# Will this change to a Trainium2 kernel pass its check?

The kernel runs 3 model parts in a row (switch, bloom560, glmedge) on the 8 cores of one Trainium2 chip. It is written with Tile and Bass and kept as a source tree under src/, which a build step joins into one file. The check builds it, runs it in the instruction-level simulator with the race detector on, and compares the outputs with a reference. The source before the change passes.

## The change

~~~diff
--- a/src/bloom560/outproj.py
+++ b/src/bloom560/outproj.py
@@ -1,6 +1,7 @@
 from src.bloom560.config import EPS, KT
 from src.common.arena import BF
 from src.common.kernel import ACTF, ALU
+from src.common.warm import warm
 HALVES = ((0, 512), (512, 1024))
 def row_bias(k, i, lo, start=False):
     return k.nc.tensor.matmul(k.a.ps[:, lo : lo + 512], k.a.ones[0:1, :], k.a.brow2[0:1, i, lo : lo + 512], start=start, stop=False, skip_group_check=True)
@@ -18,6 +19,7 @@
     return ticks
 def norm(k, ticks):
     nc, a, pe, v, s, dve, act = k.nc, k.a, k.pe, k.nc.vector, k.nc.scalar, k.dve, k.act
+    warm(k, 3, 12)
     for i, (lo, hi) in enumerate(HALVES):
         pe.wait(v, ticks[i])
         last = v.bn_stats(out=a.st2[:, i, :], in_=a.ps[:, lo:hi])
--- a/src/common/constants.py
+++ b/src/common/constants.py
@@ -19,9 +19,9 @@
 def build(k):
     a, g, pool = k.a, k.nc.gpsimd, k.pool
     def ramp(tile, fill, compare, pattern, base=0, step=1):
-        g.affine_select(out=tile[:], in_=tile[:], pattern=pattern, compare_op=compare, fill=fill, base=base, channel_multiplier=step)
+        return g.affine_select(out=tile[:], in_=tile[:], pattern=pattern, compare_op=compare, fill=fill, base=base, channel_multiplier=step)
     pool.wait(g, pool(g.memset(a.ident[:], 0.0)))
-    ramp(a.ident, 1.0, ALU.not_equal, [[-1, 128]])
+    ident = pool(ramp(a.ident, 1.0, ALU.not_equal, [[-1, 128]]))
     for tile in (a.flip, a.future, a.below, a.blocks, a.zeros):
         g.memset(tile[:], 0.0)
     early = pool(g.memset(a.ones[:], 1.0))
@@ -36,7 +36,7 @@
     pool.wait(g, pool(g.iota(a.counti[:, 0:32], pattern=[[16, 2], [1, 16]], base=0, channel_multiplier=0)))
     pool.wait(g, pool(g.tensor_copy(a.pos16[:].rearrange("p a j -> p (a j)"), a.counti[:, 0:32])))
     late = pool(g.iota(a.counti[:, 0:1], pattern=[[0, 1]], base=0, channel_multiplier=1))
-    return early, late
+    return ident, early, late
 def build_rows(k, late):
     a, v, dve = k.a, k.nc.vector, k.dve
     k.pool.wait(v, late)
--- a/src/switch/sections.py
+++ b/src/switch/sections.py
@@ -15,7 +15,7 @@
         pool=constants.ALL + " gx2 bx2 wext2 r1 r1h r1l v1 mix1 qa1 qb1",
     ):
         nc.scalar.preload_act_table_set(LN_EXP)
-        early, late = constants.build(k)
+        ident, _, late = constants.build(k)
         ones = k.pool(nc.gpsimd.memset(a.v1[:, :, :, 64:65], 1.0))
         for tile in (a.qa1, a.qb1, a.mix1):
             zeros = k.pool(nc.gpsimd.memset(tile[:], 0.0))
@@ -36,8 +36,7 @@
         bloom_load.load_vectors(k)
         columns.load_turned(k)
         bloom_load.load_out_projection(k)
-        k.pool.wait(nc.tensor, early)
-        warm(k, 0, 4)
+        k.pool.wait(nc.tensor, ident)
         ready, last = {}, {}
         for i in range(4):
             front.turn(k, got_x, ready, i)
~~~

## Review

The diff moves a warm call: it adds warm(k, 3, 12) in norm of src/bloom560/outproj.py and drops warm(k, 0, 4) in src/switch/sections.py. Which lines define warm, and which other lines of src/ call it or import it?

~~~text
$ grep -rnE warm src
src/bloom560/sections.py:4:from src.common.warm import warm
src/bloom560/sections.py:16:        warm(k, 6, 6)
src/bloom560/sections.py:33:        warm(k, 3, 16)
src/bloom560/sections.py:45:        warm(k, 2, 12)
src/bloom560/attention.py:4:from src.common.warm import warm
src/bloom560/attention.py:51:        warm(k, out[:, 0:512], 2)
src/bloom560/attention.py:70:            warm(k, 4 + s % 2, 2)
src/bloom560/attention.py:139:    idle = lambda: warm(k, 7, 1)
src/switch/sections.py:6:from src.common.warm import warm
src/switch/sections.py:40:        warm(k, 0, 4)
src/switch/sections.py:76:        warm(k, 6, 8)
src/switch/sections.py:91:        warm(k, 5, 12)
src/common/warm.py:1:def warm(k, bank, n):
src/glmedge/sections.py:2:from src.common.warm import warm
src/glmedge/sections.py:12:        warm(k, 3, 12)
src/glmedge/sections.py:17:        warm(k, 3, 12)
~~~

The grep showed warm defined at src/common/warm.py:1 and called at three places in src/switch/sections.py, three in src/bloom560/sections.py, three in src/bloom560/attention.py and two in src/glmedge/sections.py. Which operands does warm read, which PSUM bytes does it write, and does it wait on anything?

~~~text
$ cat -n src/common/warm.py | sed -n '1,30p'
1	def warm(k, bank, n):
2	    out = k.a.bank(bank) if isinstance(bank, int) else bank
3	    for _ in range(n):
4	        k.nc.tensor.matmul(out, k.a.zeros[:, 0:128], k.a.zeros[:], start=True, stop=True)
~~~

Those lines showed warm multiplying a.zeros by a.zeros into the given bank with start=True, with no wait inside. The diff shows zeros memset before early and after ident. In src/switch/sections.py, where the wait changes from early to ident, what does the tensor engine run next, and which constants does it need?

~~~text
$ cat -n src/switch/sections.py | sed -n '1,80p'
1	from src.bloom560 import load as bloom_load
2	from src.bloom560 import prepare
3	from src.common import columns, constants
4	from src.common.norm import LN_EXP
5	from src.common.order import finished, section
6	from src.common.warm import warm
7	from src.switch import attention, experts, front, load, outproj, qkv, route
8	def attend(k):
9	    nc, a = k.nc, k.a
10	    with section(
11	        k, "switch_attention",
12	        pe="ps ident zeros x1all h1t r1h r1l w_qkv qa1 qb1 k1 p1 pt1 v1 nat1 flip",
13	        act="ps x1all junk_s r1 rb1 h1t w_qkv w_raw ga1f v1 s1 negm1 p1 pt1",
14	        dve="ps ga1 gm1 ga1f gm1f x1all junk_v r1 rb1 h1t w_qkv w_raw k1 qa1 qb1 row16 same16 count counti bias_a bias_b s1 negm1 pt1 rec1 nat1 mix1",
15	        pool=constants.ALL + " gx2 bx2 wext2 r1 r1h r1l v1 mix1 qa1 qb1",
16	    ):
17	        nc.scalar.preload_act_table_set(LN_EXP)
18	        early, late = constants.build(k)
19	        ones = k.pool(nc.gpsimd.memset(a.v1[:, :, :, 64:65], 1.0))
20	        for tile in (a.qa1, a.qb1, a.mix1):
21	            zeros = k.pool(nc.gpsimd.memset(tile[:], 0.0))
22	        left_out = prepare.zero(k)
23	        got_x = front.load_x(k, 0)
24	        got_c = columns.direct(k, a.ga1, "switch_g_a", 6)
25	        got_w = qkv.load_w(k, (1, 0))
26	        got_x |= front.load_x(k, 1)
27	        got_w |= qkv.load_w(k, (2,))
28	        k.find_index()
29	        route.load_gates(k)
30	        got_b = load.load_bias(k)
31	        got_m = columns.direct(k, a.gm1, "switch_g_m", 6)
32	        load.load_out_projection(k)
33	        load.load_own_tokens(k)
34	        load.load_expert(k)
35	        bloom_load.load_qkv(k, left_out)
36	        bloom_load.load_vectors(k)
37	        columns.load_turned(k)
38	        bloom_load.load_out_projection(k)
39	        k.pool.wait(nc.tensor, early)
40	        warm(k, 0, 4)
41	        ready, last = {}, {}
42	        for i in range(4):
43	            front.turn(k, got_x, ready, i)
44	            front.square(k, got_x, i, last)
45	        nc.vector.wait_ge(*got_c)
46	        gain = k.dve(nc.vector.tensor_copy(a.ga1f[:], a.ga1[:]))
47	        folded = qkv.fold_gain(k, got_w, gain, (0, 1))
48	        squared = dict(last)
49	        for i in range(4, 8):
50	            front.turn(k, got_x, ready, i)
51	            if i == 4:
52	                rb0, r0 = front.rstd(k, 0, squared)
53	            front.square(k, got_x, i, last)
54	        k.pool.wait(nc.vector, zeros)
55	        qkv.project_qk(k, 0, ready, folded, rb0)
56	        rb1, r1 = front.rstd(k, 1, last)
57	        folded_v = qkv.fold_gain(k, got_w, gain, (2,))
58	        qkv.project_qk(k, 1, ready, folded, rb1)
59	        queries = qkv.query_b(k)
60	        v0 = qkv.project_v(k, 0, folded_v, r0, ones, ready[6])
61	        v1 = qkv.project_v(k, 1, folded_v, r1, ones, ready[7])
62	        ready = [(k.dve, queries), (k.act, v1), (k.pool, late)]
63	        attention.attention(k, {"ready": ready, "zeros": zeros, "bias": got_b})
64	        nc.vector.wait_ge(*got_m)
65	        k.dve(nc.vector.tensor_copy(a.gm1f[:], a.gm1[:]))
66	        constants.build_rows(k, late)
67	def dispatch(k):
68	    a = k.a
69	    with section(
70	        k, "switch_dispatch",
71	        pe="ps ident selg compact xo got1 wo1 sel h1 rhl zeros below mown mexp ones mall blocks nrowb",
72	        act="ps junk_s rr",
73	        dve="ps gown gownf mown rank sel pos16 selg gall mall mine mexp nrow nrowb cnt ncmax flag row16 val compact count comb expand h1 rr rhl",
74	    ):
75	        route.sender(k)
76	        warm(k, 6, 8)
77	        outproj.select(k, outproj.project(k))
78	        finished(k, k.act, "sent")
79	        finished(k, k.dve, "sent")
80	        route.turn(k, route.receiver(k))
~~~

The diff also changes norm in src/bloom560/outproj.py, which now warms bank 3 before its loop. What lies around norm, and which bytes of a.ps does it read?

~~~text
$ cat -n src/bloom560/outproj.py | sed -n '1,60p'
1	from src.bloom560.config import EPS, KT
2	from src.common.arena import BF
3	from src.common.kernel import ACTF, ALU
4	HALVES = ((0, 512), (512, 1024))
5	def row_bias(k, i, lo, start=False):
6	    return k.nc.tensor.matmul(k.a.ps[:, lo : lo + 512], k.a.ones[0:1, :], k.a.brow2[0:1, i, lo : lo + 512], start=start, stop=False, skip_group_check=True)
7	def project(k):
8	    nc, a = k.nc, k.a
9	    for lo, _ in HALVES:
10	        row_bias(k, 0, lo, start=True)
11	    for lo, hi, at in ((0, 512, 0), (512, 768, 512), (768, 1024, 0)):
12	        nc.tensor.matmul(a.ps[:, lo:hi], a.ident[:], a.y0b[:, at : at + hi - lo], start=False, stop=False, skip_group_check=True)
13	    ticks = []
14	    for lo, hi in HALVES:
15	        for r in range(8):
16	            last = nc.tensor.matmul(a.ps[:, lo:hi], a.got2[:, r, :], a.wo2[:, r, lo:hi], start=False, stop=r == 7, skip_group_check=True)
17	        ticks.append(k.pe(last))
18	    return ticks
19	def norm(k, ticks):
20	    nc, a, pe, v, s, dve, act = k.nc, k.a, k.pe, k.nc.vector, k.nc.scalar, k.dve, k.act
21	    for i, (lo, hi) in enumerate(HALVES):
22	        pe.wait(v, ticks[i])
23	        last = v.bn_stats(out=a.st2[:, i, :], in_=a.ps[:, lo:hi])
24	    dve.wait(v, dve(last))
25	    dve.wait(s, dve(v.bn_aggr(out=a.mv2[:], in_=a.st2[:, 0:2, :])))
26	    act.wait(s, act(s.activation(a.mv2[:, 1:2], a.mv2[:, 1:2], ACTF.Ln, bias=EPS)))
27	    rstd = act(s.activation(a.mv2[:, 1:2], a.mv2[:, 1:2], ACTF.Exp, scale=-0.5))
28	    act.wait(v, rstd)
29	    shift = dve(v.scalar_tensor_tensor(a.shift2[:], a.mv2[:, 0:1], -1.0, a.mv2[:, 1:2], op0=ALU.mult, op1=ALU.mult))
30	    first = dve(v.tensor_scalar(a.z3[:, 0:512], a.ps[:, 0:512], a.mv2[:, 0:1], a.mv2[:, 1:2], op0=ALU.subtract, op1=ALU.mult))
31	    dve.wait(s, shift)
32	    second = act(s.activation(a.z3[:, 512:1024], a.ps[:, 512:1024], ACTF.Identity, bias=a.shift2[:], scale=a.mv2[:, 1:2]))
33	    dve.wait(nc.tensor, first)
34	    act.wait(nc.tensor, second)
35	    ready = {}
36	    for odd, bank, eng in ((0, 2, v), (1, 7, s)):
37	        zt = a.bank(bank, dtype=BF)
38	        for t in range(odd, KT, 2):
39	            last = nc.tensor.transpose(zt[:, 64 * (t - odd) : 64 * (t - odd) + 128], a.z3[:, t::KT], a.ident[:])
40	        pe.wait(eng, pe(last))
41	        for t in range(odd, KT, 2):
42	            tile, out, g, b = zt[:, 64 * (t - odd) : 64 * (t - odd) + 128], a.h3t[:, t, :], a.gm2f[:, t : t + 1], a.bm2f[:, t : t + 1]
43	            if odd:
44	                ready[t] = act, act(s.activation(out, tile, ACTF.Identity, bias=b, scale=g))
45	            else:
46	                ready[t] = dve, dve(v.tensor_scalar(out, tile, g, b, op0=ALU.mult, op1=ALU.add))
47	    return ready
~~~

In src/switch/sections.py lines 42 to 63 the calls run through front.turn, qkv.project_qk, query_b and project_v to attention, which is given late. In outproj.py norm reads a.ps[:, 0:1024] and warm writes bank 3. Hazards: a constant other than ident read by the tensor engine before late; bank 0 or 3 shared with live data; zeros undeclared or overwritten. What do turn, square and rstd read?

~~~text
$ cat -n src/switch/front.py | sed -n '1,60p'
1	from src.common.arena import BF
2	from src.common.kernel import ACTF, ALU
3	from src.common.norm import mean_square
4	from src.switch.config import D, EPS, KT
5	ON_ACT = (1, 3, 4, 5, 7)
6	def load_x(k, half):
7	    x, got = k.ins["switch_x"][512 * half : 512 * half + 512, :].rearrange("(p i) f -> p i f", i=4), {}
8	    for i in (0, 2):
9	        ticket = k.stream.load(k.a.x1all, k.a.x1all[:, 4 * half + i : 4 * half + i + 2, :], x[:, i : i + 2, :])
10	        got |= {4 * half + i: ticket, 4 * half + i + 1: ticket}
11	    return got
12	def turn(k, got, ready, i):
13	    nc, a, pe = k.nc, k.a, k.pe
14	    nc.tensor.wait_ge(*got[i])
15	    if i >= 4:
16	        ready[i - 4][0].wait(nc.tensor, ready[i - 4][1])
17	    turned = a.bank(4 + i % 4, dtype=BF)[:, 0:D]
18	    for t in range(KT):
19	        last = nc.tensor.transpose(turned[:, 128 * t : 128 * t + 128], a.x1all[:, i, t::KT], a.ident[:])
20	    tick = pe(last)
21	    eng, c, copy = (nc.scalar, k.act, nc.scalar.copy) if i in ON_ACT else (nc.vector, k.dve, nc.vector.tensor_copy)
22	    pe.wait(eng, tick)
23	    ready[i] = c, c(copy(a.h1t[:, :, 128 * i : 128 * i + 128], turned.rearrange("p (k t) -> p k t", k=KT)))
24	def square(k, got, i, last):
25	    nc, a = k.nc, k.a
26	    eng, c, junk = (nc.scalar, k.act, a.junk_s) if i % 2 else (nc.vector, k.dve, a.junk_v)
27	    eng.wait_ge(*got[i])
28	    c.wait(eng, last.get(c, 0))
29	    last[c] = c(mean_square(nc, eng, junk[:], a.x1all[:, i, :], D, a.r1[:, i : i + 1]))
30	def rstd(k, half, last):
31	    nc, a, s, g, act, pool = k.nc, k.a, k.nc.scalar, k.nc.gpsimd, k.act, k.pool
32	    cols = slice(4 * half, 4 * half + 4)
33	    k.dve.wait(s, last[k.dve])
34	    act.wait(s, last[act])
35	    act.wait(s, act(s.activation(a.r1[:, cols], a.r1[:, cols], ACTF.Ln, bias=EPS)))
36	    r1 = act(s.activation(a.r1[:, cols], a.r1[:, cols], ACTF.Exp, scale=-0.5))
37	    act.wait(g, r1)
38	    pool.wait(g, pool(g.tensor_copy(a.r1h[:, cols], a.r1[:, cols])))
39	    terms = pool(g.tensor_tensor(a.r1l[:, cols], a.r1[:, cols], a.r1h[:, cols], op=ALU.subtract))
40	    pool.wait(nc.tensor, terms)
41	    for i in range(4):
42	        for term in (a.r1h, a.r1l):
43	            row = term[:, 4 * half + i : 4 * half + i + 1].broadcast_to([128, 128])
44	            last = nc.tensor.matmul(a.bank(half)[:, 128 * i : 128 * i + 128], row, a.ident[:], start=term is a.r1h, stop=term is a.r1l)
45	    k.pe.wait(s, k.pe(last))
46	    return act(s.copy(a.rb1[:, 512 * half : 512 * half + 512], a.bank(half))), r1
~~~

The hazards stand as named: ident alone before late, bank 3 in norm, and zeros in the section of norm. src/bloom560/sections.py was shown by the warm grep to call warm(k, 3, 16) at line 33 and warm(k, 2, 12) at line 45. Which section calls norm, does it list zeros and ps for the tensor engine, and what precedes and follows it?

~~~text
$ cat -n src/bloom560/sections.py | sed -n '1,60p'
1	from src.bloom560 import attention, front, load, mlp, outproj, prepare
2	from src.common.norm import LN_EXP
3	from src.common.order import finished, section
4	from src.common.warm import warm
5	from src.glmedge import front as glm_front
6	from src.glmedge import load as glm_load
7	from src.glmedge import mlp as glm_mlp
8	from src.switch import combine
9	def begin(k):
10	    with section(
11	        k, "bloom_norm",
12	        pe="ps comb back_in ident z2 zeros",
13	        act="ps y0b mv2 z2t",
14	        dve="y0b st2 mv2 z2 qa2 qb2 ka2 kb2 v2",
15	    ):
16	        warm(k, 6, 6)
17	        front.norm(k, *combine.combine(k))
18	        finished(k, k.dve, "z2t", "ps")
19	        prepare.pad(k)
20	def attend(k):
21	    with section(
22	        k, "bloom_attention",
23	        pe="ps ident wqkv2 zall2_0 zall2_1 vt2 qa2 qb2 ka2 kb2 cc2 future pt2 v2 nat2 zeros",
24	        act="ps bias2 qa2 ka2 qb2 vt2 v2 slr2 pt2 mix2",
25	        dve="ps bias2 qb2 kb2 alibi2 negm2 slr2 cc2 rec2 nat2",
26	        pool="strip3",
27	    ):
28	        glm_front.constants(k)
29	        def loads():
30	            load.load_up(k, (2, 7))
31	            load.load_row_biases(k)
32	            load.load_down(k, range(5))
33	        warm(k, 3, 16)
34	        attention.attention(k, loads)
35	def feed(k):
36	    nc = k.nc
37	    with section(
38	        k, "bloom_mlp",
39	        pe="ps zeros ones brow2 ident y0b got2 wo2 z3 h3t hid2 y1b " + " ".join(f"wd2_{i}" for i in range(8)),
40	        act="ps mv2 shift2 z3 h3t gm2f bm2f hid2 cols r3",
41	        dve="st2 mv2 shift2 z3 h3t gm2f bm2f junk3 r3 strip3 own3 g3 g3f w3u",
42	    ):
43	        late = load.load_down(k, (5, 6, 7))
44	        gain = glm_load.load_gain(k)
45	        warm(k, 2, 12)
46	        ticks = outproj.project(k)
47	        k.pe.wait(nc.sync, ticks[1])
48	        loaded = glm_load.load_gate_up(k) | {"g": gain}
49	        ready = outproj.norm(k, ticks)
50	        glm_front.own_rows(k)
51	        gelu = mlp.up(k, ready)
52	        finished(k, k.pe, *(f"wu2_{i}" for i in range(8)))
53	        k.pe.wait(nc.sync, k.pe.n)
54	        glm_load.load_down(k)
55	        nc.scalar.preload_act_table_set(LN_EXP)
56	        glm_mlp.fold(k, loaded, "gate", range(8))
57	        glm_mlp.fold(k, loaded, "up", range(4))
58	        done = mlp.down(k, gelu, late)
59	        glm_front.scale(k, *glm_front.round_rows(k, done))
60	        finished(k, k.dve, "z4", "ps", "w3g")
~~~

bloom_mlp lists zeros and ps for the tensor engine; at line 47 nc.sync waits for ticks[1], then load_gate_up runs, ahead of norm and its new warm. Through terms, rstd orders the tensor engine behind all Pool work of constants.build. New hazard: a load released by ticks[1] may overwrite zeros. Where are zeros, w3g, w3u and the banks placed?

~~~text
$ grep -rnE 'zeros|w3g|w3u|def bank|"ps"' src
src/bloom560/sections.py:12:        pe="ps comb back_in ident z2 zeros",
src/bloom560/sections.py:18:        finished(k, k.dve, "z2t", "ps")
src/bloom560/sections.py:23:        pe="ps ident wqkv2 zall2_0 zall2_1 vt2 qa2 qb2 ka2 kb2 cc2 future pt2 v2 nat2 zeros",
src/bloom560/sections.py:39:        pe="ps zeros ones brow2 ident y0b got2 wo2 z3 h3t hid2 y1b " + " ".join(f"wd2_{i}" for i in range(8)),
src/bloom560/sections.py:41:        dve="st2 mv2 shift2 z3 h3t gm2f bm2f junk3 r3 strip3 own3 g3 g3f w3u",
src/bloom560/sections.py:60:        finished(k, k.dve, "z4", "ps", "w3g")
src/bloom560/load.py:3:def load_qkv(k, zeros):
src/bloom560/load.py:5:    k.pool.wait(k.nc.sync, zeros)
src/switch/experts.py:37:def down(k, hid, zeros):
src/switch/experts.py:39:    k.pool.wait(nc.tensor, zeros)
src/switch/sections.py:12:        pe="ps ident zeros x1all h1t r1h r1l w_qkv qa1 qb1 k1 p1 pt1 v1 nat1 flip",
src/switch/sections.py:21:            zeros = k.pool(nc.gpsimd.memset(tile[:], 0.0))
src/switch/sections.py:54:        k.pool.wait(nc.vector, zeros)
src/switch/sections.py:63:        attention.attention(k, {"ready": ready, "zeros": zeros, "bias": got_b})
src/switch/sections.py:71:        pe="ps ident selg compact xo got1 wo1 sel h1 rhl zeros below mown mexp ones mall blocks nrowb",
src/switch/sections.py:85:        pe="ps sent_in compact hc w_e_gate w_e_up hid1 w_e_down expand eo zeros ident vrows wraw2 ba2 wext2 bx2",
src/switch/attention.py:84:    u.k.pool.wait(nc.vector, ticks["zeros"])
src/common/warm.py:4:        k.nc.tensor.matmul(out, k.a.zeros[:, 0:128], k.a.zeros[:], start=True, stop=True)
src/common/arena.py:25:        self.ps = nc.alloc_psum_tensor("ps", [128, 4096], F32)
src/common/arena.py:26:    def bank(self, b, n=1, dtype=F32):
src/common/constants.py:15:    ("zeros", [512], BF),
src/common/constants.py:18:ALL = "ident flip future below blocks ones zeros count pos16 row16 counti"
src/common/constants.py:25:    for tile in (a.flip, a.future, a.below, a.blocks, a.zeros):
src/glmedge/sections.py:7:        pe="ps w3g w3u x4n x4 own3 y1b hid3 wd3 zeros ident",
src/glmedge/sections.py:16:    with section(k, "glm_sum", pe="ps same16 parts3 zeros", act="ps y2b", dve="ps y2b"):
src/glmedge/mlp.py:13:    w = a.w3g if name == "gate" else a.w3u
src/glmedge/mlp.py:33:        for i, w in enumerate((a.w3g, a.w3u)):
src/glmedge/plan.py:3:    **stack(WO2, ("w3g", [2, 8, 768], BF), ("w3u", [2, 8, 768], BF), end=A0 + 22_016),
src/glmedge/load.py:6:    for name, tile in (("gate", a.w3g), ("up", a.w3u)):
~~~

The new warm in norm writes bank 3 after project, and norm uses banks 2 and 7 for its transposes. src/bloom560/sections.py line 51 runs mlp.up after norm and line 58 runs mlp.down. Do these write bank 3 on the tensor engine with a fresh start, and does any earlier reader of bank 3 remain open?

~~~text
$ cat -n src/bloom560/mlp.py | sed -n '1,50p'
1	from src.bloom560.config import FT, KT
2	from src.bloom560.outproj import HALVES, row_bias
3	from src.common.columns import turned
4	from src.common.kernel import ACTF
5	def up(k, ready):
6	    nc, a, pe, act, s = k.nc, k.a, k.pe, k.act, k.nc.scalar
7	    ticks = []
8	    for g in range(FT // 4):
9	        bank = a.bank(3 + g % 4)
10	        if g >= 4:
11	            act.wait(nc.tensor, ticks[g - 4])
12	        for m in range(4 * g, 4 * g + 4):
13	            for t in range(KT):
14	                if g == 0:
15	                    ready[t][0].wait(nc.tensor, ready[t][1])
16	                w = getattr(a, f"wu2_{t}")
17	                last = nc.tensor.matmul(bank[:, 128 * (m % 4) : 128 * (m % 4) + 128], w[:, 128 * m : 128 * m + 128], a.h3t[:, t, :], start=t == 0, stop=t == KT - 1)
18	        pe.wait(s, pe(last))
19	        for m in range(4 * g, 4 * g + 4):
20	            last = s.activation(a.hid2[:, m, :], bank[:, 128 * (m % 4) : 128 * (m % 4) + 128], ACTF.Gelu_apprx_tanh, bias=turned(a, "bloom560_b_up", m))
21	        ticks.append(act(last))
22	    return ticks
23	def down(k, ticks, late):
24	    nc, a = k.nc, k.a
25	    done = []
26	    for lo, hi in HALVES:
27	        row_bias(k, 1, lo)
28	        for m in range(FT):
29	            k.act.wait(nc.tensor, ticks[m // 4])
30	            if lo == 0 and m % 4 == 0 and m // 4 in late:
31	                nc.tensor.wait_ge(*late[m // 4])
32	            w = getattr(a, f"wd2_{m // 4}")
33	            last = nc.tensor.matmul(a.ps[:, lo:hi], a.hid2[:, m, :], w[:, m % 4, lo:hi], start=False, stop=m == FT - 1, skip_group_check=True)
34	        done.append(k.pe(last))
35	    return done
~~~

mlp.up starts each bank 3 block with start=True, after the warm, on the same engine; mlp.down uses only a.ps HALVES. glmedge/plan.py line 3 stacks w3g and w3u from WO2 up to A0 + 22_016. Still open: does that span hold zeros, and where do A0, WO2, wo2 and the constants lie?

~~~text
$ grep -rnE '\bA0\b|WO2\b|CONST|def stack|TILES|wo2", \[|got2", \[|constants\.|plan\.' src
src/main.py:27:    arena = Arena(tc, constants.PLAN, switch_plan.PLAN, switch_plan.ROUTE, switch_plan.FALLBACK, bloom_plan.PLAN, glm_plan.PLAN)
src/bloom560/plan.py:1:from src.common.arena import A0, BF, F32, W0, WD2, WO2, WQ2, WU2, stack
src/bloom560/plan.py:5:    **stack(WO2, ("wo2", [8, 1024], BF)),
src/bloom560/plan.py:6:    **stack(WQ2, ("wraw2", [3, 6, 128], BF), ("wqkv2", [6, 3, 128], BF), end=A0),
src/bloom560/plan.py:10:        A0,
src/bloom560/plan.py:12:        ("vt2", [1024], BF), ("v2", [8, 130], BF), ("pt2", [4, 512], BF), ("nat2", [4, 64], BF), end=A0 + 22_016,
src/bloom560/plan.py:14:    **stack(A0 + 22_016, ("zall2_0", [8, 6, 64], BF), ("zall2_1", [8, 6, 64], BF), ("mix2", [8, 128], BF), ("got2", [8, 128], BF)),
src/bloom560/plan.py:15:    **stack(A0 + 22_016, ("hid2", [32, 128], BF), ("h3t", [8, 128], BF), ("z3", [1024], BF)),
src/bloom560/plan.py:16:    **stack(A0 + 38_944, ("y1b", [1024], BF), ("brow2", [2, 1024], BF), end=A0 + 45_088),
src/bloom560/plan.py:18:        A0 + 47_136,
src/bloom560/plan.py:21:        ("cc2", [2, 8, 2], BF), ("rec2", [8], F32), ("bias2", [4], F32), ("st2", [4, 6], F32), ("mv2", [2], F32), ("shift2", [1], F32), end=A0 + 48_160,
src/switch/sections.py:15:        pool=constants.ALL + " gx2 bx2 wext2 r1 r1h r1l v1 mix1 qa1 qb1",
src/switch/sections.py:18:        early, late = constants.build(k)
src/switch/sections.py:66:        constants.build_rows(k, late)
src/switch/plan.py:1:from src.common.arena import A0, BF, F32, I32, WD2, WU2, stack
src/switch/plan.py:10:    **stack(A0, ("x1all", [8, 768], BF), ("h1t", [6, 1024], BF)),
src/switch/plan.py:12:    **stack(A0, ("s1", [2, 1024], F32), ("p1", [2, 1024], BF), ("pt1", [2, 1024], BF), ("nat1", [4, 64], BF)),
src/switch/plan.py:13:    **stack(A0 + 24_576, ("qa1", [1024], BF), ("k1", [1024], BF), ("v1", [8, 2, 65], BF), ("qb1", [512], BF), ("mix1", [8, 128], BF), ("got1", [8, 128], BF)),
src/switch/plan.py:15:        A0 + 35_872,
src/switch/plan.py:21:        A0,
src/switch/plan.py:23:        ("back", [2, 768], BF), ("relu1", [2, SLOTS], F32), end=A0 + 22_016,
src/switch/plan.py:26:        A0 + 48_160,
src/switch/plan.py:27:        ("r1", [8], F32), ("r1h", [8], BF), ("r1l", [8], BF), ("negm1", [12], F32), ("rec1", [4], F32), ("rr", [8], F32), ("rhl", [2], BF), end=A0 + 48_640,
src/switch/plan.py:31:    A0 + 18_912,
src/switch/plan.py:33:    ("fhid", [128], BF), ("fgate", [1], F32), ("fterm", [2, 768], BF), end=A0 + 35_872,
src/common/arena.py:6:WD2, WU2, WO2, WQ2 = 0, 65_536, 131_072, 147_456
src/common/arena.py:7:A0 = 158_208
src/common/arena.py:21:            for name, (offset, free, dtype) in plan.items():
src/common/arena.py:29:def stack(base, *items, end=BYTES):
src/glmedge/plan.py:1:from src.common.arena import A0, BF, F32, WO2, WU2, stack
src/glmedge/plan.py:3:    **stack(WO2, ("w3g", [2, 8, 768], BF), ("w3u", [2, 8, 768], BF), end=A0 + 22_016),
src/glmedge/plan.py:5:    **stack(A0 + 22_016, ("part3", [2048], BF), ("parts3", [2048], BF)),
src/glmedge/plan.py:6:    **stack(A0 + 22_016, ("z4", [1024], BF)),
src/glmedge/plan.py:8:    **stack(A0 + 30_208, ("hid3", [6, 128], BF), ("gate3", [768], F32), ("x4", [8, 128], BF), ("junk3", [512], BF), end=A0 + 38_400),
src/glmedge/plan.py:9:    **stack(A0 + 45_088, ("x4n", [1024], BF)),
src/glmedge/plan.py:11:        A0 + 38_400,
src/glmedge/plan.py:13:        end=A0 + 38_944,
src/glmedge/plan.py:15:    **stack(A0 + 48_160, ("strip3", [240], BF)),
~~~

src/bloom560/sections.py wraps norm in a section, and src/bloom560/mlp.py gave no reader of bank 3 before the warm. Any such reader would lie in an earlier section; the one before it in that file, bloom_attention, names ps in lines 23 to 25 for the tensor, scalar and vector engines. How does section in src/common/order.py order ps and zeros at its entry?

~~~text
$ cat -n src/common/order.py | sed -n '1,60p'
1	from contextlib import contextmanager
2	class Counter:
3	    def __init__(self, tc, name, engine):
4	        self.sem, self.engine, self.n = tc.alloc_semaphore(name), engine, 0
5	        self.seen = {}
6	    def __call__(self, ins, by=1):
7	        ins.then_inc(self.sem, by)
8	        self.n += by
9	        return self.n
10	    def wait(self, engine, tick):
11	        if tick > self.seen.get(engine, 0):
12	            engine.wait_ge(self.sem, tick)
13	            self.seen[engine] = tick
14	    def reset(self):
15	        self.n, self.seen = 0, {}
16	def finished(k, counter, *names):
17	    k.early.setdefault((counter.sem, counter.n), []).extend(getattr(k.a, x)[:] for x in names)
18	@contextmanager
19	def section(k, name, **uses):
20	    counters = dict(pe=k.pe, act=k.act, dve=k.dve, pool=k.pool)
21	    for c in counters.values():
22	        c.reset()
23	    k.stream.reset()
24	    k.early, done = {}, {}
25	    with k.tc.tile_critical(name=name, done=done):
26	        yield
27	        for which, names in uses.items():
28	            c = counters[which]
29	            assert c.n, (name, which)
30	            done.setdefault((c.sem, c.n), []).extend(getattr(k.a, x)[:] for x in names.split())
31	        for key, tensors in (*k.early.items(), *k.stream.done.items()):
32	            done.setdefault(key, []).extend(tensors)
~~~

The plan lines bound w3g and w3u from WO2 = 131_072 to A0 + 22_016 with A0 = 158_208. order.py lists tiles per engine at its last counted tick. Not shown: where zeros lie, and what tile_critical does with a listed tile such as zeros that the tensor engine no longer reads in switch_attention. Where does constants.PLAN place zeros, and in what order does build write?

~~~text
$ cat -n src/common/constants.py | sed -n '1,60p'
1	from src.common.arena import BF, C0, F32, stack
2	from src.common.columns import NT
3	from src.common.kernel import ALU
4	PLAN = stack(
5	    C0,
6	    ("vrows", [128], BF),
7	    ("cols", [NT], F32),
8	    ("ga1", [6], BF), ("gm1", [6], BF), ("ga1f", [6], F32), ("gm1f", [6], F32),
9	    ("ident", [128], BF),
10	    ("flip", [128], BF),
11	    ("future", [128], BF),
12	    ("below", [128], BF),
13	    ("blocks", [128], BF),
14	    ("ones", [128], BF),
15	    ("zeros", [512], BF),
16	    ("same16", [16], BF),
17	)
18	ALL = "ident flip future below blocks ones zeros count pos16 row16 counti"
19	def build(k):
20	    a, g, pool = k.a, k.nc.gpsimd, k.pool
21	    def ramp(tile, fill, compare, pattern, base=0, step=1):
22	        g.affine_select(out=tile[:], in_=tile[:], pattern=pattern, compare_op=compare, fill=fill, base=base, channel_multiplier=step)
23	    pool.wait(g, pool(g.memset(a.ident[:], 0.0)))
24	    ramp(a.ident, 1.0, ALU.not_equal, [[-1, 128]])
25	    for tile in (a.flip, a.future, a.below, a.blocks, a.zeros):
26	        g.memset(tile[:], 0.0)
27	    early = pool(g.memset(a.ones[:], 1.0))
28	    pool.wait(g, early)
29	    ramp(a.flip, 1.0, ALU.not_equal, [[1, 128]], base=-127)
30	    ramp(a.future, -1.0e30, ALU.is_ge, [[1, 128]], step=-1)
31	    ramp(a.below, 1.0, ALU.is_ge, [[-1, 128]])
32	    ramp(a.blocks, 0.0625, ALU.is_ge, [[-16, 8], [0, 16]])
33	    g.iota(a.counti[:, 0:192], pattern=[[1, 192]], base=0, channel_multiplier=0)
34	    pool.wait(g, pool(g.iota(a.counti[:, 192:256], pattern=[[1, 64]], base=128, channel_multiplier=0)))
35	    pool.wait(g, pool(g.tensor_copy(a.count[:], a.counti[:])))
36	    pool.wait(g, pool(g.iota(a.counti[:, 0:32], pattern=[[16, 2], [1, 16]], base=0, channel_multiplier=0)))
37	    pool.wait(g, pool(g.tensor_copy(a.pos16[:].rearrange("p a j -> p (a j)"), a.counti[:, 0:32])))
38	    late = pool(g.iota(a.counti[:, 0:1], pattern=[[0, 1]], base=0, channel_multiplier=1))
39	    return early, late
40	def build_rows(k, late):
41	    a, v, dve = k.a, k.nc.vector, k.dve
42	    k.pool.wait(v, late)
43	    dve.wait(v, dve(v.tensor_scalar(a.counti[:, 0:1], a.counti[:, 0:1], 15, None, op0=ALU.bitwise_and)))
44	    dve.wait(v, dve(v.tensor_copy(a.row16[:, 0:1], a.counti[:, 0:1])))
45	    v.tensor_scalar(a.same16[:], a.count[:, 0:16], a.row16[:, 0:1], None, op0=ALU.is_equal)
46	    return dve(v.tensor_scalar(a.row16[:, 1:2], a.row16[:, 0:1], 16.0, None, op0=ALU.add))
~~~

The plan lines gave w3g and w3u a span ending at A0 + 22_016, and src/common/order.py line 25 passes done to tile_critical. Where in lib/concourse is tile_critical defined?

~~~text
$ grep -rnE 'tile_critical|done\b' lib/concourse
(library or docs, not printed)
~~~

The last lines showed zeros stacked from C0 in constants.PLAN, and build still making Pool wait for early before ramping flip; the lib grep pointed to lib/concourse/tile_rust.pyi:849 for tile_critical, unread. So the numeric value of C0 and the treatment of a listed but untouched zeros remain open. Does the changed kernel pass the check?

## Verdict

1. The change lets the tensor engine start switch_attention after ident instead of early, drops four warm matmuls on bank 0, and adds twelve on bank 3 in norm.
2. Ident: constants.py:23 orders the memset before the ramp, and the new tick follows that ramp. front.py:12-23 needs ident and x1all. Before rstd's matmuls, front.py:40 waits for terms, a Pool tick issued after build; sections.py:62 still passes late to attention. Flip still follows early at constants.py:28.
3. Bank 0: rstd writes all 512 columns with its own start (front.py:41-44) before project_qk, so losing the warm leaves nothing unwritten there.
4. Bank 3: norm uses banks 0, 1, 2 and 7. mlp.up runs later on the same engine and starts each bank 3 block afresh (mlp.py:9-17). Readers in bloom_attention are listed under ps at its end (order.py:27-30); the entry wait in tile_critical was not read, so this likely holds.
5. The heaviest risk is zeros being overwritten by load_gate_up, released at bloom560/sections.py:47. w3g and w3u end at A0 + 22_016, while zeros lie in the constants stack at C0. The value of C0 was not read; glmedge sections still list zeros, so overlap is unlikely.
6. Open: zeros stays listed for the tensor engine in switch_attention though no warm remains there; likely harmless. No added wait can block.

Forecast: passes.

## The check

~~~text
tile_stack_switch_bloom560_glmedge.py: 39 modules, 1580 lines
Relative error of output 0 in the simulator: 4.050e-03
Relative error of output 1 in the simulator: 6.750e-03
Relative error of output 2 in the simulator: 8.000e-03
1 passed
~~~

## What the pass rests on

The changed kernel passed with relative errors 4.050e-03, 6.750e-03 and 8.000e-03. Before the first transposes of front.turn, the tensor engine waits for ident at the new line and, inside turn at src/switch/front.py:14, for got_x from k.stream.load at line 9. Which engine issues the stream's loads, and can Pool order reach the tensor engine through got_x?

~~~text
$ grep -rnE 'stream|class Stream|dma_start|def load\(' src/common
src/common/stream.py:2:class Stream:
src/common/stream.py:9:    def load(self, tensor, out, in_):
src/common/stream.py:15:        self.queue.dma_start(out=out, in_=in_).then_inc(sem, 16)
src/common/order.py:23:    k.stream.reset()
src/common/order.py:31:        for key, tensors in (*k.early.items(), *k.stream.done.items()):
src/common/columns.py:9:    return k.stream.load(tile, tile[0:rows, 0:n], vec[first : first + rows * n].rearrange("(p c) -> p c", c=n))
src/common/columns.py:12:    return [k.stream.load(rows, rows[AT[name] : AT[name] + n, :], k.ins[name][:].rearrange("(c p) -> c p", p=128)) for name, n in TURNED]
src/common/exchange.py:17:    with tc.collective(replica_groups=CORES, shared_outs=[every], sems=1, stream=part.tensor.name) as cc:
src/common/exchange.py:33:    sync.dma_start(out=rows[:, :, 0, :], in_=tile[:])
src/common/exchange.py:37:            sync.dma_start(out=rows[b, :, 1:, :], in_=part)
src/common/exchange.py:41:    k.nc.sync.dma_start(out=out[0:16, :], in_=tile[0:16, :])
src/common/exchange.py:43:    on_rank0(k, lambda: k.nc.sync.dma_start(out=out[16:, :], in_=every[16:, :]))
src/common/kernel.py:4:from src.common.stream import Stream
src/common/kernel.py:13:        self.stream = Stream(tc)
~~~

In src/switch/sections.py the wait is now on ident. Which lines of src/switch name ident or wait on the Pool counter, so that the reader that loses its order can be named exactly?

~~~text
$ grep -rnE 'ident|pool\.wait' src/switch
src/switch/experts.py:39:    k.pool.wait(nc.tensor, zeros)
src/switch/fallback.py:11:        nc.tensor.transpose(turned[:, 128 * t : 128 * t + 128], a.fh[:, t::KT], a.ident[:])
src/switch/fallback.py:39:            nc.tensor.matmul(a.ps[:, lo:hi], a.ident[:], a.fterm[:, i, lo:hi], start=False, stop=i == 1, skip_group_check=True)
src/switch/sections.py:12:        pe="ps ident zeros x1all h1t r1h r1l w_qkv qa1 qb1 k1 p1 pt1 v1 nat1 flip",
src/switch/sections.py:18:        ident, _, late = constants.build(k)
src/switch/sections.py:39:        k.pool.wait(nc.tensor, ident)
src/switch/sections.py:53:        k.pool.wait(nc.vector, zeros)
src/switch/sections.py:70:        pe="ps ident selg compact xo got1 wo1 sel h1 rhl zeros below mown mexp ones mall blocks nrowb",
src/switch/sections.py:84:        pe="ps sent_in compact hc w_e_gate w_e_up hid1 w_e_down expand eo zeros ident vrows wraw2 ba2 wext2 bx2",
src/switch/route.py:60:        nc.tensor.transpose(bank[:, 128 * h : 128 * h + 128], a.selg[:, h, :], a.ident[:])
src/switch/route.py:62:            last = nc.tensor.transpose(bank[:, 256 + 256 * s + 128 * h : 384 + 256 * s + 128 * h], a.compact[:, h, 128 * s : 128 * s + 128], a.ident[:])
src/switch/front.py:19:        last = nc.tensor.transpose(turned[:, 128 * t : 128 * t + 128], a.x1all[:, i, t::KT], a.ident[:])
src/switch/front.py:38:    pool.wait(g, pool(g.tensor_copy(a.r1h[:, cols], a.r1[:, cols])))
src/switch/front.py:40:    pool.wait(nc.tensor, terms)
src/switch/front.py:44:            last = nc.tensor.matmul(a.bank(half)[:, 128 * i : 128 * i + 128], row, a.ident[:], start=term is a.r1h, stop=term is a.r1l)
src/switch/outproj.py:10:        nc.tensor.matmul(a.ps[:, lo:hi], a.ident[:], a.xo[:, lo:hi], start=True, stop=False)
src/switch/attention.py:41:            last = nc.tensor.transpose(a.bank(4 + n % 2, dtype=BF)[:, 128 * j : 128 * j + 128], keys, a.ident[:])
src/switch/attention.py:84:    u.k.pool.wait(nc.vector, ticks["zeros"])
src/switch/qkv.py:55:    k.pool.wait(s, ones)
~~~

The greps showed that src/common/stream.py:15 issues the load on self.queue, but not which engine that is. The tensor engine's first ident reader in src/switch/front.py is the transpose at line 19. Which engine is self.queue, and does the stream's semaphore carry any order from Pool?

~~~text
$ cat -n src/common/stream.py | sed -n '1,30p'
1	RING = 16
2	class Stream:
3	    def __init__(self, tc):
4	        self.queue = tc.nc.sync
5	        self.ring = [tc.alloc_semaphore(f"load{i}") for i in range(RING)]
6	        self.next, self.counts, self.done = 0, [0] * RING, {}
7	    def reset(self):
8	        self.counts, self.done = [0] * RING, {}
9	    def load(self, tensor, out, in_):
10	        i = self.next
11	        self.next = (i + 1) % RING
12	        sem = self.ring[i]
13	        if self.counts[i]:
14	            self.queue.wait_ge(sem, self.counts[i])
15	        self.queue.dma_start(out=out, in_=in_).then_inc(sem, 16)
16	        self.counts[i] += 16
17	        self.done.setdefault((sem, self.counts[i]), []).append(tensor[:])
18	        return sem, self.counts[i]
19	def landed(engine, *tickets):
20	    for sem, count in tickets:
21	        engine.wait_ge(sem, count)
~~~

src/common/stream.py:4 answers that the stream issues on nc.sync with its own ring semaphores, so those lines show no Pool tick reaching the tensor engine through got_x. Does the check still pass when the tensor engine no longer waits for ident ahead of the first transposes in front.turn?

The wait at src/switch/sections.py:39 orders the ident memset and ramp on Pool (src/common/constants.py) before the first transposes on the tensor engine (src/switch/front.py:19). The next wait of the tensor engine there, got_x at front.py:14, covers a load from nc.sync and carries no Pool tick; rstd's Pool wait at front.py:40 comes after the turns of i = 0 to 4. Without this wait those transposes are unordered with Pool's writes of ident, and the race detector should report it.

~~~diff
--- a/src/switch/sections.py
+++ b/src/switch/sections.py
@@ -36,7 +36,6 @@
         bloom_load.load_vectors(k)
         columns.load_turned(k)
         bloom_load.load_out_projection(k)
-        k.pool.wait(nc.tensor, ident)
         ready, last = {}, {}
         for i in range(4):
             front.turn(k, got_x, ready, i)
~~~

Likely a data race: RaceCondition on ident between Pool's affine_select or memset in constants.build and the tensor engine's transpose at src/switch/front.py:19; the build should succeed, and the values read are likely right because the load lands later.

~~~text
tile_stack_switch_bloom560_glmedge.py: 39 modules, 1579 lines
E   concourse.bass_interp.WorkerRaceCondition: Worker process crashed during simulation: 1 (exit code 1), 2 (exit code 1), 3 (exit code 1), 4 (exit code 1), 5 (exit code 1), 6 (exit code 1), 7 (exit code 1), 8 (exit code 1)
E   Worker 1 raised bass_rust.RaceCondition: Single-core race (core 0)
E   READ(timed_kernel/ident_100) without proper synchronization with prior op WRITE(timed_kernel/ident_100) which is Pool instruction #5, but this READ is only synchronized with Pool instructions through #4.
E   Prior Instruction I-266 :  PL Memset out=[dt.bfloat16@timed_kernel/ident_100_set:[[128, 128], [1, 128]]] mode=Const constant=0  update:S[pool]++1 layer=timed_kernel
E   Current Instruction I-403 :  PE Matmult wait:S[load0]>=16 out=[dt.bfloat16@ps_set+4096:[[8192, 128], [1, 128]]] in=[dt.bfloat16@timed_kernel/ident_100_set:[[128, 128], [1, 128]], dt.bfloat16@timed_kernel/x1all_117_set:[[6144, 128], [6, 128]]] start_tensor_calc=True stop_tensor_calc=True is_transpose=True tile_size=(128, 128) tile_position=(0, 0)  layer=timed_kernel
E   Prior WRITE AP: PhysicalAccessPattern(ap=[[128, 128], [1, 128]], offset=0, dtype=dt.bfloat16, dynamic_ap_info=None, memref='timed_kernel/ident_100', memsetref='timed_kernel/ident_100_set', shape_register=None, bass_ap=None)
E   Current READ AP: PhysicalAccessPattern(ap=[[128, 128], [1, 128]], offset=0, dtype=dt.bfloat16, dynamic_ap_info=None, memref='timed_kernel/ident_100', memsetref='timed_kernel/ident_100_set', shape_register=None, bass_ap=None)
E   Shadow view of prior WRITE:4
E   Shadow view of current READ:4
E   Prior Instruction Traceback:
E     File "test_sim_stack_switch_bloom560_glmedge.py", line 1161, in test_tile_stack_switch_bloom560_glmedge
E       _rtest()
E     File "test_sim_stack_switch_bloom560_glmedge.py", line 867, in test_tile_stack_switch_bloom560_glmedge
E       _ret = tile_stack_switch_bloom560_glmedge_kernel(tc, ins, outs)
E     File "src/main.py:29, in tile_stack_switch_bloom560_glmedge_kernel
E       schedule__run(k)
E     File "src/schedule.py:10, in schedule__run
E       switch_sections__attend(k)
E     File "src/switch/sections.py:18, in switch_sections__attend
E       ident, _, late = common_constants__build(k)
E     File "src/common/constants.py:23, in common_constants__build
E       pool.wait(g, pool(g.memset(a.ident[:], 0.0)))
E   Current Instruction Traceback:
E     File "test_sim_stack_switch_bloom560_glmedge.py", line 1161, in test_tile_stack_switch_bloom560_glmedge
E       _rtest()
E     File "test_sim_stack_switch_bloom560_glmedge.py", line 867, in test_tile_stack_switch_bloom560_glmedge
E       _ret = tile_stack_switch_bloom560_glmedge_kernel(tc, ins, outs)
E     File "src/main.py:29, in tile_stack_switch_bloom560_glmedge_kernel
E       schedule__run(k)
E     File "src/schedule.py:10, in schedule__run
E       switch_sections__attend(k)
E     File "src/switch/sections.py:41, in switch_sections__attend
E       switch_front__turn(k, got_x, ready, i)
E     File "src/switch/front.py:19, in switch_front__turn
E       last = nc.tensor.transpose(turned[:, 128 * t : 128 * t + 128], a.x1all[:, i, t::switch_config__KT], a.ident[:])
E   caused by RuntimeError: in instruction I-403: OpDebugInfo(OpDebugInfoData { op_name: None, tensorizer_id: None, filename: Some("tile_stack_switch_bloom560_glmedge.py"), lineno: Some(1155), bass_funcname: Some("switch_front__turn"), kernel_name: Some("test_tile_stack_switch_bloom560_glmedge:timed_kernel"), 
E   (The other workers' errors are in this exception's `raised`, and on stderr.)
1 failed
~~~

## Why

In src/switch/sections.py the tensor engine waits, before front.turn transposes with a.ident, for the Pool tick ident, taken on the ramp that follows the memset of a.ident in src/common/constants.py. The changed kernel passed with this wait. With it deleted, the check raised RaceCondition: the transpose at src/switch/front.py:19, waiting on load0, read ident without synchronization with the memset at constants.py:23. The runs do not isolate the dropped warm on bank 0, the added warm on bank 3, or the placement of zeros against w3g and w3u. In these versions the kernel held where the tensor engine, before its first transpose with ident in switch_attention, waited for a Pool tick taken at or after ident's ramp, and raced where that wait was removed.

Read before the verdict: src/common/warm.py:1-30, src/switch/sections.py:1-80, src/bloom560/outproj.py:1-60, src/switch/front.py:1-60, src/bloom560/sections.py:1-60, src/bloom560/mlp.py:1-50, src/common/order.py:1-60, src/common/constants.py:1-60.
